# Will this change to a Trainium2 kernel pass its check?

The kernel runs 3 model parts in a row (fastc, vitl, phimoe) on the 8 cores of one Trainium2 chip. It is written with Tile and Bass and kept as a source tree under src/, which a build step joins into one file. The check builds it, runs it in the instruction-level simulator with the race detector on, and compares the outputs with a reference. The source before the change passes.

## The change

~~~diff
--- a/src/vitl/last.py
+++ b/src/vitl/last.py
@@ -20,16 +20,21 @@
         dve.wait(pe.did(last))
         kept = dve.did(nc.vector.tensor_scalar(h.last_x[:, :], x, h.flag[:, 0:1], None, ALU.mult))
         own.up(1)
-        pe.wait(hid)
-        share = m.arena.bank(6)[:, 128:384]
-        for k in range(8):
-            for j in range(4):
-                last = nc.tensor.matmul(share[:, ROWS * k : ROWS * k + ROWS], lhsT=v.down[0][:, j, k:1024:8], rhs=h.last_hid[:, j, :], start=j == 0, stop=j == 3)
-        dve.wait(pe.did(last), kept)
+        share, ended = m.arena.bank(6)[:, 128:384], []
+        def second():
+            pe.wait(hid)
+            for k in range(8):
+                for j in range(4):
+                    last = nc.tensor.matmul(share[:, ROWS * k : ROWS * k + ROWS], lhsT=v.down[0][:, j, k:1024:8], rhs=h.last_hid[:, j, :], start=j == 0, stop=j == 3)
+                    if k < 7 or j < 3:
+                        yield
+            ended.append(pe.did(last))
+        own.up(4, between=second())
+        dve.wait(*ended, kept)
         made = dve.did(nc.vector.scalar_tensor_tensor(h.share[:, :], share, 1 / SLOPE, h.last_x[:, :], ALU.mult, ALU.add))
-        done.at(pe.now(), v.xb, h.ident32, v.down[0], h.last_hid, m.arena.pairs[3])
+        done.at(ended[0], v.xb, h.ident32, v.down[0], h.last_hid, m.arena.pairs[3])
         done.at(hid, h.last_hid, v.b_up, m.arena.pairs[3])
         done.at(made, h.last_x, h.flag, h.share, m.arena.pairs[3])
-        own.up(15)
+        own.up(11)
         own.end()
 
--- a/src/vitl/mlp.py
+++ b/src/vitl/mlp.py
@@ -13,13 +13,14 @@
     def use(self, tick, *tensors):
         for t in tensors:
             self.used[tick[0], id(t)] = tick, t
-    def up(self, n, hT={}):
+    def up(self, n, hT={}, between=iter(())):
         m, v, nc = self.m, self.v, self.m.nc
         for t in range(self.t, self.t + n):
             b, w = self.banks.take(), v.up[t // 8]
             ps = m.arena.bank(b)[:, 0:128]
             for i, k in enumerate(in_turn(8)):
                 m.pe.wait(hT.get(k))
+                next(between, None)
                 last = nc.tensor.matmul(ps, lhsT=w[:, k, t % 8 * 128 : t % 8 * 128 + 128], rhs=v.hT[:, k, :], start=i == 0, stop=i == 7)
             ready = m.pe.did(last)
             m.act.wait(ready)
~~~

## Review

The diff interleaves the second() matmuls on bank 6 with own.up(4) in src/vitl/last.py. Which banks, waits and accumulation groups surround that hunk, and is own.up's count still the same?

~~~text
$ cat -n src/vitl/last.py | sed -n '1,60p'
1	from src.common.engines import section
2	from src.common.names import ACT, ALU
3	from src.phimoe.config import LAST, ROWS
4	from src.vitl.config import SLOPE
5	def last_mlp(m, v, h, own):
6	    nc, pe, act, dve, rows = m.nc, m.pe, m.act, m.dve, slice(LAST, LAST + ROWS)
7	    with section(m, "vl_last") as done:
8	        own.begin(done)
9	        ps = [m.arena.bank(6)[:, ROWS * j : ROWS * j + ROWS] for j in range(4)]
10	        for j in range(4):
11	            for k in range(8):
12	                last = nc.tensor.matmul(ps[j], lhsT=v.up[0][:, k, 128 * j : 128 * j + 128], rhs=h.last_got[:, k, :], start=k == 0, stop=k == 7)
13	        act.wait(pe.did(last))
14	        for j in range(4):
15	            hid = act.did(nc.scalar.activation(out=h.last_hid[:, j, :], in_=ps[j], func=ACT.Silu, scale=SLOPE, bias=v.b_up[:, j : j + 1]))
16	        done.at(pe.now(), h.last_got, v.up[0])
17	        x = m.arena.bank(7)[:, 0:256]
18	        for k in range(8):
19	            last = nc.tensor.transpose(x[:, ROWS * k : ROWS * k + ROWS], v.xb[rows, k:1024:8], h.ident32[rows, rows])
20	        dve.wait(pe.did(last))
21	        kept = dve.did(nc.vector.tensor_scalar(h.last_x[:, :], x, h.flag[:, 0:1], None, ALU.mult))
22	        own.up(1)
23	        pe.wait(hid)
24	        share = m.arena.bank(6)[:, 128:384]
25	        for k in range(8):
26	            for j in range(4):
27	                last = nc.tensor.matmul(share[:, ROWS * k : ROWS * k + ROWS], lhsT=v.down[0][:, j, k:1024:8], rhs=h.last_hid[:, j, :], start=j == 0, stop=j == 3)
28	        dve.wait(pe.did(last), kept)
29	        made = dve.did(nc.vector.scalar_tensor_tensor(h.share[:, :], share, 1 / SLOPE, h.last_x[:, :], ALU.mult, ALU.add))
30	        done.at(pe.now(), v.xb, h.ident32, v.down[0], h.last_hid, m.arena.pairs[3])
31	        done.at(hid, h.last_hid, v.b_up, m.arena.pairs[3])
32	        done.at(made, h.last_x, h.flag, h.share, m.arena.pairs[3])
33	        own.up(15)
34	        own.end()
~~~

The diff adds a next(between, None) inside the matmul loop of up in src/vitl/mlp.py. What are the waits there?

~~~text
$ cat -n src/vitl/mlp.py | sed -n '1,75p'
1	from src.common.engines import Banks, section
2	from src.common.names import ACT, ALU
3	from src.common.norms import in_turn
4	from src.vitl.config import PIECES, SLOPE
5	class Own:
6	    def __init__(self, m, v):
7	        self.m, self.v, self.t, self.piece, self.k = m, v, 0, 0, 0
8	    def begin(self, done, banks=(0, 1, 2, 3)):
9	        self.done, self.banks, self.made, self.used = done, Banks(self.m, banks), {}, {}
10	    def end(self):
11	        for tick, tensor in self.used.values():
12	            self.done.at(tick, tensor)
13	    def use(self, tick, *tensors):
14	        for t in tensors:
15	            self.used[tick[0], id(t)] = tick, t
16	    def up(self, n, hT={}):
17	        m, v, nc = self.m, self.v, self.m.nc
18	        for t in range(self.t, self.t + n):
19	            b, w = self.banks.take(), v.up[t // 8]
20	            ps = m.arena.bank(b)[:, 0:128]
21	            for i, k in enumerate(in_turn(8)):
22	                m.pe.wait(hT.get(k))
23	                last = nc.tensor.matmul(ps, lhsT=w[:, k, t % 8 * 128 : t % 8 * 128 + 128], rhs=v.hT[:, k, :], start=i == 0, stop=i == 7)
24	            ready = m.pe.did(last)
25	            m.act.wait(ready)
26	            self.made[t] = m.act.did(nc.scalar.activation(out=v.hid[t // 8][:, t % 8, :], in_=ps, func=ACT.Silu, scale=SLOPE, bias=v.b_up[:, t : t + 1]))
27	            self.banks.give(b, self.made[t])
28	            self.use(ready, w, v.hT, m.arena.pairs[b // 2])
29	            self.use(self.made[t], v.hid[t // 8], v.b_up, m.arena.pairs[b // 2])
30	        self.t += n
31	    def down(self, n):
32	        m, v, nc = self.m, self.v, self.m.nc
33	        for i in range(n):
34	            (first, width, b), k = PIECES[self.piece], self.k
35	            ps, pair = m.arena.bank(b)[:, 0:width], m.arena.pairs[b // 2]
36	            m.pe.wait(self.made.get(k), None if k else self.banks.free.get(b))
37	            last = nc.tensor.matmul(ps, lhsT=v.hid[k // 8][:, k % 8, :], rhs=v.down[k // 8][:, k % 8, first : first + width], start=k == 0, stop=k == 31)
38	            self.k = (k + 1) % 32
39	            if k % 8 == 7 or i == n - 1:
40	                ready = m.pe.did(last)
41	                self.use(ready, v.hid[k // 8], v.down[k // 8], pair)
42	            if k == 31:
43	                m.dve.wait(ready)
44	                y1 = v.y1[self.piece]
45	                made = m.dve.did(nc.vector.scalar_tensor_tensor(y1[:, :], ps, 1 / SLOPE, v.xb[:, first : first + width], ALU.mult, ALU.add))
46	                self.use(made, y1, v.xb, pair)
47	                self.piece += 1
48	def rest(m, v, own, n):
49	    with section(m, "vl_rest") as done:
50	        own.begin(done)
51	        own.down(n)
52	        own.end()
~~~

The diff has 1+4+11 tiles against 1+15 before, and four tiles that call next() once per item of in_turn(8), for 32 second() matmuls. Open hazards: meaning of did and wait when interleaved, banks 0 to 3 against 6, and done.at ticks. How does src/common/engines.py, imported in both files, define them?

~~~text
$ cat -n src/common/engines.py | sed -n '1,80p'
1	from contextlib import contextmanager
2	class Line:
3	    def __init__(self, sem, engine):
4	        self.engine, self.sem, self.n, self.seen = engine, sem, 0, {}
5	    def did(self, ins):
6	        ins.then_inc(self.sem, 1)
7	        self.n += 1
8	        return self, self.n
9	    def wait(self, *ticks):
10	        for tick in ticks:
11	            if tick is None:
12	                continue
13	            line, n = tick
14	            if self.seen.get(line, 0) < n:
15	                self.engine.wait_ge(line.sem, n)
16	                self.seen[line] = n
17	    def now(self):
18	        return self, self.n
19	class Done:
20	    def __init__(self):
21	        self.pe, self.act, self.dve, self.pool, self.more = [], [], [], [], {}
22	    def at(self, tick, *tensors):
23	        line, n = tick
24	        self.more.setdefault((line.sem, n), []).extend(tensors)
25	@contextmanager
26	def section(m, name):
27	    lines = {"pe": m.pe, "act": m.act, "dve": m.dve, "pool": m.pool}
28	    for line in lines.values():
29	        line.n, line.seen = 0, {}
30	    done, table = Done(), {}
31	    with m.tc.tile_critical(name=name, done=table):
32	        yield done
33	        for key, line in lines.items():
34	            tensors = getattr(done, key)
35	            assert line.n > 0 or not tensors, (name, key)
36	            if line.n:
37	                table.setdefault((line.sem, line.n), []).extend(whole(t) for t in tensors)
38	        for key, tensors in done.more.items():
39	            table.setdefault(key, []).extend(whole(t) for t in tensors)
40	def whole(t):
41	    return t[(slice(None),) * len(t.shape)]
42	class Banks:
43	    def __init__(self, m, banks):
44	        self.m, self.banks, self.turn, self.free = m, banks, 0, {}
45	    def take(self):
46	        b = self.banks[self.turn % len(self.banks)]
47	        self.turn += 1
48	        self.m.pe.wait(self.free.get(b))
49	        return b
50	    def give(self, b, tick):
51	        self.free[b] = tick
~~~

The mlp.py read left open who calls up, and the last.py read who calls last_mlp and own.down. Which callers does a grep over src/ list?

~~~text
$ grep -rnE '\.up\(|\.down\(|last_mlp|\brest\(|Own\(|own\.|def in_turn|last_hid|last_x|h\.share|last_got' src
src/vitl/last.py:5:def last_mlp(m, v, h, own):
src/vitl/last.py:8:        own.begin(done)
src/vitl/last.py:12:                last = nc.tensor.matmul(ps[j], lhsT=v.up[0][:, k, 128 * j : 128 * j + 128], rhs=h.last_got[:, k, :], start=k == 0, stop=k == 7)
src/vitl/last.py:15:            hid = act.did(nc.scalar.activation(out=h.last_hid[:, j, :], in_=ps[j], func=ACT.Silu, scale=SLOPE, bias=v.b_up[:, j : j + 1]))
src/vitl/last.py:16:        done.at(pe.now(), h.last_got, v.up[0])
src/vitl/last.py:21:        kept = dve.did(nc.vector.tensor_scalar(h.last_x[:, :], x, h.flag[:, 0:1], None, ALU.mult))
src/vitl/last.py:22:        own.up(1)
src/vitl/last.py:27:                last = nc.tensor.matmul(share[:, ROWS * k : ROWS * k + ROWS], lhsT=v.down[0][:, j, k:1024:8], rhs=h.last_hid[:, j, :], start=j == 0, stop=j == 3)
src/vitl/last.py:29:        made = dve.did(nc.vector.scalar_tensor_tensor(h.share[:, :], share, 1 / SLOPE, h.last_x[:, :], ALU.mult, ALU.add))
src/vitl/last.py:30:        done.at(pe.now(), v.xb, h.ident32, v.down[0], h.last_hid, m.arena.pairs[3])
src/vitl/last.py:31:        done.at(hid, h.last_hid, v.b_up, m.arena.pairs[3])
src/vitl/last.py:32:        done.at(made, h.last_x, h.flag, h.share, m.arena.pairs[3])
src/vitl/last.py:33:        own.up(15)
src/vitl/last.py:34:        own.end()
src/vitl/mlp.py:48:def rest(m, v, own, n):
src/vitl/mlp.py:50:        own.begin(done)
src/vitl/mlp.py:51:        own.down(n)
src/vitl/mlp.py:52:        own.end()
src/vitl/project.py:53:        own.begin(done, (0, 1, 3))
src/vitl/project.py:54:        own.up(12, dict(enumerate(ticks)))
src/vitl/project.py:55:        own.end()
src/vitl/project.py:60:    cc.from_core(m, 7, h.last_got[:, :, :], h.last_send[:, :, :])
src/schedule.py:21:from src.vitl.last import last_mlp
src/schedule.py:68:    own = Own(m, v)
src/schedule.py:69:    with opened(m, [h.last_got[:, :, :]], 1, "last") as cc:
src/schedule.py:72:    with opened(m, [h.shares[:, :, :]], 1) as cc:
src/schedule.py:73:        last_mlp(m, v, h, own)
src/schedule.py:75:    stream.start(16, 17, 18, behind=(h.shares,))
src/schedule.py:91:        rest(m, v, own, 32 - own.k)
src/schedule.py:94:        rest(m, v, own, 64)
src/common/memory.py:110:    "ph_last_got": (28672, "project", "mlp"),
src/common/memory.py:115:    "ph_last_x": (59904, "mlp", "mlp"),
src/common/memory.py:116:    "ph_last_hid": (60928, "mlp", "mlp"),
src/common/norms.py:49:def in_turn(tiles, alone=False):
src/phimoe/rows.py:5:    return to_all(h.shares[:, :, :], h.share[:, :], "R p f -> S p R f")
src/phimoe/rows.py:11:        last = nc.tensor.matmul(y1, lhsT=m.const.ident[:, :], rhs=h.shares[:, r, :], start=r == 0, stop=r == 7)
src/phimoe/rows.py:15:    own.up(1)
src/phimoe/rows.py:25:    own.up(2)
src/phimoe/rows.py:34:    own.up(1)
src/phimoe/rows.py:35:    own.down(6)
(57 lines in all)
~~~

engines.py keeps ticks per engine that grow within a section and restart at the next, and take waits on the tick given for a bank. The grep names in_turn at src/common/norms.py:49. Does in_turn(8) yield exactly eight items, so that second() is exhausted in four tiles, or emit instructions itself?

~~~text
$ cat -n src/common/norms.py | sed -n '30,75p'
30	        m.act.wait(m.dve.did(m.nc.vector.scalar_tensor_tensor(shift[self.p, :], mean, -1.0, root, ALU.mult, ALU.mult)))
31	        for ps, cols in x[1:]:
32	            second = m.dve.did(m.nc.vector.tensor_scalar(self.xn[0][self.p, cols], ps, mean, root, ALU.subtract, ALU.mult))
33	        ps, cols = x[0]
34	        first = m.act.did(m.nc.scalar.activation(out=self.xn[0][self.p, cols], in_=ps, func=ACT.Identity, scale=root, bias=shift[self.p, :]))
35	        return first, second
36	    def norm(self, m, g, x, eps, ready):
37	        self.part(m, g, 0, x, ready)
38	        return self.apply(m, g, x, eps)
39	    def norm_both(self, m, made, eps):
40	        x0, t = made[0]()
41	        self.part(m, 0, 0, x0, t)
42	        root = self.measure(m, 0, eps)
43	        x1, t1 = made[1]()
44	        first = self.apply(m, 0, x0, eps, root)
45	        self.part(m, 1, 0, x1, t1)
46	        return [first, self.apply(m, 1, x1, eps)]
47	    def own(self):
48	        return [self.stats, self.mv, self.rstd]
49	def in_turn(tiles, alone=False):
50	    half = tiles // 2
51	    return list(range(tiles)) if alone else [k for j in range(half) for k in (half + j, j)]
52	class Turner:
53	    def __init__(self, m, done, home, rows, p=None):
54	        self.m, self.done, self.home, self.rows, self.p, self.free = m, done, home, rows, p or slice(0, 128), {}
55	        self.pitch = self.p.stop - self.p.start
56	    def flip(self, src, tiles, xn=None, first=6):
57	        m, half, ticks = self.m, tiles // 2, []
58	        for i in range(2):
59	            m.pe.wait(*(xn if xn and isinstance(xn[0], tuple) else (xn,)), self.free.get(first + i))
60	            for j in range(half):
61	                to = m.arena.bank16(first + i)[:, j * self.pitch : (j + 1) * self.pitch]
62	                t = m.nc.tensor.transpose(to, src(i * half + j), m.const.ident[self.p, self.p])
63	            ticks.append(m.pe.did(t))
64	        self.flipped = first, ticks
65	        self.done.at(ticks[1], m.arena.pairs[first // 2])
66	        return self.flipped
67	    def _bank(self, b, half):
68	        return self.m.arena.bank16(b)[:, 0 : half * self.pitch].rearrange("p (k t) -> p k t", t=self.pitch)
69	    def _read(self, b, tick):
70	        self.free[b] = tick
71	        self.done.at(tick, self.m.arena.pairs[b // 2], self.home)
72	    def plain(self, out, tiles, of=None):
73	        m, half, ticks, (first, flipped) = self.m, tiles // 2, [], of or self.flipped
74	        for i, line in enumerate((m.act, m.dve)):
75	            line.wait(flipped[i])
~~~

The grep puts last_mlp at src/schedule.py:73 and rest at 91 and 94. What does the schedule run on either side of last_mlp, and what consumes h.share, made later by the change?

~~~text
$ cat -n src/schedule.py | sed -n '45,104p'
45	        turn_out(m, f, 0)
46	        cc.send(to_next(f, v, 0))
47	        second_group(m, f)
48	        fold_bias_now(m, v)
49	        turn_keys(m, h, (0, 1))
50	        turn_out(m, f, 1)
51	        cc.send(to_next(f, v, 1))
52	def vitl(m, f, v, h, stream, y0_all):
53	    turn_bias(m, v)
54	    enter(m, v)
55	    stream.start(12, behind=v.c_all)
56	    plan, outs = rows_plan(f, v, y0_all)
57	    with opened(m, outs, 2, "aside") as cc:
58	        cc.point_to_point(m, plan, outs)
59	    stream.start(7, 13, 14)
60	    v.load_late(m, h)
61	    with opened(m, [v.mix_got[:, :, :]], 1) as cc:
62	        vl_attend.attend(m, v)
63	        cc.send(vl_attend.to_owners(v))
64	    store_rows(m, f, y0_all)
65	    prepare(m, h)
66	    turn_keys(m, h, (2, 3))
67	    stream.start(15, behind=(v.mix_got,))
68	    own = Own(m, v)
69	    with opened(m, [h.last_got[:, :, :]], 1, "last") as cc:
70	        project(m, v, h, own)
71	        last_to_all(m, h, cc)
72	    with opened(m, [h.shares[:, :, :]], 1) as cc:
73	        last_mlp(m, v, h, own)
74	        cc.send(shares_to_all(h))
75	    stream.start(16, 17, 18, behind=(h.shares,))
76	    return own
77	def phimoe(m, v, h, own):
78	    store = m.nc.sync.dma_start
79	    rows = m.outs[1][:, :].rearrange("(r p) f -> p r f", p=128)
80	    def y1_out(i):
81	        cols = slice(PIECES[i][0], PIECES[i][0] + PIECES[i][1])
82	        store(out=rows[:, 0, cols], in_=v.y1[i][:, :])
83	        store(out=rows[:, 1:8, cols], in_=h.y1_all[i][:, 1:8, :])
84	    y1 = [(h.y1_all[i][:, :, :], v.y1[i][:, :]) for i in range(len(PIECES))]
85	    with opened(m, [out for out, _ in y1[:2]], 2, "aside") as cc:
86	        ph_attend.attend(m, h, own)
87	        cc.gather(m, *y1[:2])
88	    with opened(m, [h.mix_all[:, :, :]], 1) as cc:
89	        cc.send(mix_to_all(h))
90	    with opened(m, [*(out for out, _ in y1[2:]), h.y2_all[:, :]], len(PIECES) - 1, "aside") as cc:
91	        rest(m, v, own, 32 - own.k)
92	        cc.gather(m, y1[2])
93	        collect(m, h)
94	        rest(m, v, own, 64)
95	        leave(m, h)
96	        cc.gather(m, *y1[3:], (y2_of_all(h), h.y2[:, :]))
97	    for _ in on_core_0(m, SP):
98	        for i in range(len(PIECES)):
99	            y1_out(i)
100	        store(out=m.outs[2][:, 0:256], in_=h.y2[:, :])
101	        store(out=m.outs[2][:, 256:2048], in_=h.y2_all[:, 256:2048])
102	def run(m):
103	    y0_all = m.nc.dram_tensor("y0_all", [1280, 512], BF16)
104	    stream = Stream(m)
~~~

The grep put ph_last_hid and ph_last_x at src/common/memory.py:115-116. Which other entries share their bytes or those of hid?

~~~text
$ cat -n src/common/memory.py | sed -n '60,135p'
60	    "fc_u": (35456, "conv", "conv"),
61	    "vl_c_all0": (51200, "conv", "enter"),
62	    "vl_c_all1": (56320, "conv", "enter"),
63	    "vl_rows": (208896, "conv", "ffn2"),
64	    "vl_bv": (209984, "conv", "out"),
65	    "vl_gb16": (209408, "conv", "out"),
66	    "ph_rows": (210496, "conv", "keys"),
67	    "ph_flag": (209440, "conv", "mlp"),
68	    "vl_V": (13952, "ffn2", "vattend"),
69	    "vl_b_o": (25600, "ffn2", "project"),
70	    "fc_y00": (40960, "ffn2", "vattend"),
71	    "vl_qT": (43008, "ffn2", "vattend"),
72	    "vl_kT": (47104, "ffn2", "vattend"),
73	    "vl_cols": (209152, "ffn2", "project"),
74	    "vl_gain": (209920, "ffn2", "ffn2"),
75	    "vl_bv2": (210240, "ffn2", "enter"),
76	    "fc_cT0": (16064, "out", "enter"),
77	    "fc_cT1": (16704, "out", "enter"),
78	    "fc_y01": (41984, "out", "vattend"),
79	    "vl_bias": (209952, "out", "enter"),
80	    "vl_c": (2048, "enter", "enter"),
81	    "vl_rinv": (209536, "enter", "vattend"),
82	    "vl_up2": (12288, "enter", "enter"),
83	    "ph_gb_rows": (27648, "enter", "keys"),
84	    "vl_b_up": (12544, "enter", "pattend"),
85	    "vl_PT0": (2048, "vattend", "vattend"),
86	    "vl_PT1": (6144, "vattend", "vattend"),
87	    "vl_mix_send": (18432, "vattend", "project"),
88	    "vl_mix_got": (20480, "vattend", "mlp"),
89	    "vl_xr": (24576, "enter", "project"),
90	    "vl_b_down": (35840, "vattend", "project"),
91	    "ph_cols": (210752, "keys", "pattend"),
92	    "ph_gb": (210784, "keys", "pattend"),
93	    "ph_own_rows": (211904, "keys", "leave"),
94	    "ident32": (210944, "keys", "pattend"),
95	    "ph_mask": (211456, "keys", "pattend"),
96	    "ph_tiles16": (211520, "keys", "keys"),
97	    "ph_rot": (211648, "keys", "pattend"),
98	    "ph_avg": (14912, "keys", "pattend"),
99	    "ph_ones": (15168, "keys", "pattend"),
100	    "vl_mixT": (22528, "project", "project"),
101	    "vl_xb": (31744, "project", "leave"),
102	    "vl_n_stats": (37888, "project", "project"),
103	    "vl_n_mv": (27648, "project", "project"),
104	    "vl_n_rstd": (27680, "project", "project"),
105	    "vl_shift": (27712, "project", "project"),
106	    "vl_n_xn0": (38016, "project", "project"),
107	    "vl_hT": (40096, "project", "pattend"),
108	    "ph_last_send": (59392, "project", "mlp"),
109	    "vl_down3": (43008, "keys", "leave"),
110	    "ph_last_got": (28672, "project", "mlp"),
111	    "vl_hid0": (2048, "mlp", "leave"),
112	    "vl_hid1": (4096, "mlp", "leave"),
113	    "vl_hid2": (6144, "mlp", "leave"),
114	    "vl_hid3": (8192, "mlp", "leave"),
115	    "ph_last_x": (59904, "mlp", "mlp"),
116	    "ph_last_hid": (60928, "mlp", "mlp"),
117	    "ph_share": (12800, "mlp", "pattend"),
118	    "ph_shares": (22528, "mlp", "pattend"),
119	    "ph_y1T": (29184, "pattend", "leave"),
120	    "vl_y10": (10240, "pattend", "leave"),
121	    "ph_xT": (15680, "pattend", "pattend"),
122	    "ph_c": (15936, "pattend", "pattend"),
123	    "ph_sq": (16448, "pattend", "pattend"),
124	    "ph_diag": (16704, "pattend", "pattend"),
125	    "ph_root": (13312, "keys", "pattend"),
126	    "ph_cn": (16768, "pattend", "pattend"),
127	    "ph_scaled": (17280, "pattend", "pattend"),
128	    "ph_hT": (18304, "pattend", "pattend"),
129	    "ph_raw": (18944, "pattend", "pattend"),
130	    "ph_qk": (19104, "pattend", "pattend"),
131	    "ph_vT": (19264, "pattend", "pattend"),
132	    "ph_v_new": (19296, "pattend", "pattend"),
133	    "ph_sT": (19552, "pattend", "pattend"),
134	    "ph_s_new": (20064, "pattend", "pattend"),
135	    "ph_P": (20128, "pattend", "pattend"),
~~~

engines.py calls wait_ge and tile_critical, and the change interleaves two accumulation groups on one engine. What files and lines in lib/concourse handle tile_critical's done table and the start flag of a matmul?

~~~text
$ grep -rnE 'def tile_critical|def wait_ge|done\b.*table|accumulation group|pending_zero|zero.region|accum.*group|start_flag' lib/concourse
(library or docs, not printed)
~~~

in_turn(8) gives eight items, so 32 next() calls exhaust second() on tile 4. The last grep pointed to lib/concourse/numerics/pe.py:38, einsum.py:718 and tile_rust.pyi:849. Do passes of groups in two banks, now interleaved, keep their sums?

~~~text
$ cat -n lib/concourse/numerics/pe.py | sed -n '20,80p'
(library or docs, not printed)
~~~

memory.py showed vl_hid0 at 2048, last_hid at 60928 and last_x at 59904 but no banks. Where are the arena's banks and pairs and the tensors v.down, v.up and v.hid set in src/?

~~~text
$ grep -rnE 'def bank|pairs\b.*=|self\.(up|down|hid|hT|xb)\b.*=|"vl_(up|down)|"ph_flag|def did|wait_ge' src
src/vitl/state.py:31:        self.xb = at("vl_xb", [128, 1024], F32)
src/vitl/state.py:34:        self.hT = at("vl_hT", [128, 8, 128], BF16)
src/vitl/state.py:35:        self.hid = [at(f"vl_hid{j}", [128, 8, 128], BF16) for j in range(4)]
src/vitl/state.py:43:        self.up = [stream.place(f"vl_up{j}", 8 + j, 0, 8, 1024) for j in range(4)]
src/vitl/state.py:44:        self.down = [stream.place(f"vl_down{j}", 12 + j, 0, 8, 1024) for j in range(3)] + [at("vl_down3", [128, 8, 1024], BF16)]
src/vitl/state.py:47:            stream.load(f"vl_up{j}", 8 + j, self.up[j], [(self.up[j][:, :, 128 * t : 128 * (t + n)], up[:, :, m.ds(u * 512, 128 * n)]) for t, u, n in parts])
src/vitl/state.py:48:            stream.load(f"vl_down{j}", 12 + j, self.down[j], [(self.down[j][:, t : t + n, :], down[:, m.ds(u * 4, n), :]) for t, u, n in parts])
src/vitl/state.py:49:        self.up2 = at("vl_up2", [128, 2, 32], F32)
src/common/arena.py:9:        self.pairs = [nc.alloc_psum_tensor(f"banks{2 * i}{2 * i + 1}", [128, 2, BANK], F32) for i in range(4)]
src/common/arena.py:22:    def bank(self, i):
src/common/arena.py:24:    def bank16(self, i):
src/common/engines.py:5:    def did(self, ins):
src/common/engines.py:15:                self.engine.wait_ge(line.sem, n)
src/common/memory.py:67:    "ph_flag": (209440, "conv", "mlp"),
src/common/memory.py:82:    "vl_up2": (12288, "enter", "enter"),
src/common/memory.py:109:    "vl_down3": (43008, "keys", "leave"),
src/phimoe/state.py:18:        self.flag = at("ph_flag", [128, 1], F32)
src/phimoe/state.py:37:        self.hT = at("ph_hT", [128, 2, 8, OWN], BF16)
src/fastc/state.py:20:        self.hT = at("fc_hT", [128, GROUPS, 4, ROWS], BF16)
src/fastc/state.py:28:        self.hid = at("fc_hid", [128, GROUPS, 16, ROWS], BF16)
~~~

engines.py relies on PE order, and a wait for hid now stands before a matmul of another group. Which lines of docs/ describe PE order, the start flag and interleaved groups in PSUM?

~~~text
$ grep -rnE '[Ii]nterleav|accumulation group|start=True|start flag|in order|program order' docs
(library or docs, not printed)
~~~

By lib/concourse/numerics/pe.py:38-39, passes that follow one another within a group are summed into PSUM in the order in which they were issued, and docs/trainium-docs/memories/02-psum.md:14 limits what a start=True clears to the bank containing its output, on the quadrants written. The grep placed bank at src/common/arena.py:22. Do banks 0 to 3 of Own and bank 6 of share map to separate 2 KiB banks?

~~~text
$ cat -n src/common/arena.py | sed -n '1,30p'
1	from src.common.memory import FIXED_AT, PLAN, RING_AT, SLAB, SLOT, verify
2	from src.common.names import BF16, F32
3	BANK = 512
4	class Arena:
5	    def __init__(self, nc):
6	        self.nc, self.sizes = nc, {}
7	        self.base = (nc.sbuf_base + 31) // 32 * 32
8	        self.slab = nc.alloc_sbuf_tensor("slab", [128, SLAB // 4], F32)
9	        self.pairs = [nc.alloc_psum_tensor(f"banks{2 * i}{2 * i + 1}", [128, 2, BANK], F32) for i in range(4)]
10	    def at(self, name, shape, dtype):
11	        size = 4 if dtype == F32 else 2
12	        for n in shape[1:]:
13	            size *= n
14	        self.sizes[name] = size
15	        return self.nc.alloc_sbuf_tensor_at(name, shape, dtype, offset=self.base + PLAN[name][0])
16	    def on(self, name, shape, dtype, offset):
17	        assert RING_AT <= offset < FIXED_AT + SLOT
18	        return self.nc.alloc_sbuf_tensor_at(name, shape, dtype, offset=self.base + offset)
19	    def check(self):
20	        assert self.sizes.keys() == PLAN.keys(), self.sizes.keys() ^ PLAN.keys()
21	        verify(self.sizes)
22	    def bank(self, i):
23	        return self.pairs[i // 2][:, i % 2, :]
24	    def bank16(self, i):
25	        return self.bank(i).bitcast(BF16)
~~~

src/common/arena.py:22-23 maps bank 6 to pairs[3] and banks 0 to 3 to pairs[0] and pairs[1], so the interleaved groups never share a bank. The internals of tile_critical were not read and stay open, weighed as unlikely to matter. Does the changed kernel pass?

## Verdict

1. Change: the 32 matmuls into share now alternate with those of Own tiles 1 to 4 of this section (its first tile being 0); 11 tiles follow, so 1+4+11 equals the old 1+15.
2. Generator: in_turn(8) (norms.py:50-51) gives 8 items, so up(4) calls next 32 times. There are 31 yields; call 32 issues the last matmul and appends the tick. ended[0] exists before dve.wait. The default iter(()) is empty, so other callers are unchanged.
3. Semaphores: did (engines.py:5-8) increments in issue order; the share tick precedes that of tile 4, and line.n stays monotonic. ended[0] names the share matmul, as pe.now() did before.
4. Reads of last_hid and reuse of bank 6: pe.wait(hid) runs at the first next, before any share matmul. Share takes columns 128:384.
5. PSUM: arena.py:22-23 puts share in bank 6; begin at last.py:8 uses banks 0 to 3 (mlp.py:8). What a start=True clears, the has_written bits, lies in the bank containing its output, on the quadrants written (02-psum.md:14), so neither group clears the other's. Each group keeps its issue order.
6. Bank 0 at tile 4: take waits for the ACT tick of tile 0, which is later than hid, so seen skips nothing needed.
7. Deadlock: hid needs matmuls at last.py:12, tile 0's activation needs tile 0's matmuls, both ahead on PE. No PE wait names the DVE result made.
8. Release: own.end() records the last tick per engine and tensor that Own used; the share tensors also keep theirs. The code of tile_critical was not read, so this part is open; the table has the same form as before. Heaviest risk is step 5, and it holds.

Forecast: passes.

## The check

~~~text
tile_stack_fastc_vitl_phimoe.py: 39 modules, 2026 lines
Relative error of output 0 in the simulator: 3.701e-03
Relative error of output 1 in the simulator: 4.550e-03
Relative error of output 2 in the simulator: 5.669e-03
1 passed
~~~

## What the pass rests on

The check passed, with relative errors up to 5.669e-03. Two open groups in one bank are covered at docs/trainium-docs/memories/02-psum.md:156: what would hardware and simulator do there?

~~~text
$ cat -n docs/trainium-docs/memories/02-psum.md | sed -n '103,166p'
(library or docs, not printed)
~~~

Line 156 says that, with two groups open at once in one bank and quadrant, the second one's start=True clears the bits of the first, whose partial sum is then replaced, not added to, by its following start=False matmul; line 166 opens a list of places where the simulator departs from silicon and raises. Do the lines after it say whether an open group in the bank is refused?

~~~text
$ cat -n docs/trainium-docs/memories/02-psum.md | sed -n '166,185p'
(library or docs, not printed)
~~~

Line 169 says that, for matmuls without skip_group_check=True, the simulator allows a single open group in each bank and quadrant, and raises on a start=True where a group is still open. With Own's tile 1 moved to bank 6, does the check stop on a PE matmul of that tile?

Own's tiles 1 to 4 and the sums in share are open at the same time, which is safe because Own's banks 0 to 3 are not bank 6. The patch replaces bank 1 by bank 6 for this section. Tile 1 then writes columns 0:128, while share uses 128:384, so bytes stay disjoint and pe.wait(hid) still covers the earlier reads. The first share matmul opens a group that needs three more passes, and tile 1's own start=True follows at once. The group check of the simulator should refuse it.

~~~diff
--- a/src/vitl/last.py
+++ b/src/vitl/last.py
@@ -5,7 +5,7 @@
 def last_mlp(m, v, h, own):
     nc, pe, act, dve, rows = m.nc, m.pe, m.act, m.dve, slice(LAST, LAST + ROWS)
     with section(m, "vl_last") as done:
-        own.begin(done)
+        own.begin(done, (0, 6, 2, 3))
         ps = [m.arena.bank(6)[:, ROWS * j : ROWS * j + ROWS] for j in range(4)]
         for j in range(4):
             for k in range(8):
~~~

The build should succeed, and the simulator should raise an error on a matmul with start=True in mlp.py's up, because an accumulation group is still open in bank 6; likely no output is compared.

~~~text
tile_stack_fastc_vitl_phimoe.py: 39 modules, 2026 lines
E   concourse.bass_interp.WorkerFailure: Worker process crashed during simulation: 2 (exit code 1), 3 (exit code 1), 4 (exit code 1), 5 (exit code 1), 7 (exit code 1), 8 (exit code 1)
E   Worker 2 raised RuntimeError: I-4385: start=True matmul into banks67 clears the has_written bits of its PSUM bank on partitions 0-127 while an accumulation group is still open there (no stop=True yet): that group's next start=False matmul would overwrite its partial sums instead of accumulating
E   caused by RuntimeError: in instruction I-4385: OpDebugInfo(OpDebugInfoData { op_name: None, tensorizer_id: None, filename: Some("tile_stack_fastc_vitl_phimoe.py"), lineno: Some(1483), bass_funcname: Some("vitl_mlp__Own.up"), kernel_name: Some("test_tile_stack_fastc_vitl_phimoe:timed_kernel"), 
E   (The other workers' errors are in this exception's `raised`, and on stderr.)
1 failed
~~~

## Why

In src/vitl/last.py the changed kernel alternates the matmuls into share, in bank 6, with those of four of Own's tiles, which take banks 1, 2, 3 and 0. A share group and a tile's group are thus open at once, in different PSUM banks, and the check passed. With only bank 1 replaced by bank 6 in own.begin, the run failed: a start=True matmul of Own.up into banks67 was refused, because a group was still open in its bank on partitions 0-127. The columns, 0:128 and 128:384, were disjoint even then. The runs do not isolate pe.wait(hid) or the tick in ended. To carry away: in these runs, alternating the matmuls of two open groups held with the groups in different banks, and failed when one group's start=True reached the bank where the other was still open.

Read before the verdict: src/vitl/last.py:1-60, src/vitl/mlp.py:1-75, src/common/engines.py:1-80, src/common/norms.py:30-75, src/schedule.py:45-104, src/common/memory.py:60-135, lib/concourse/numerics/pe.py:20-80, src/common/arena.py:1-30.
